# Will this change to a Trainium2 kernel pass its check?

The kernel runs 3 model parts in a row (tinystar, lstm, stablelm) on the 8 cores of one Trainium2 chip. It is written with Tile and Bass and kept as a source tree under src/, which a build step joins into one file. The check builds it, runs it in the instruction-level simulator with the race detector on, and compares the outputs with a reference. The source before the change passes.

## The change

~~~diff
--- a/src/common/stream.py
+++ b/src/common/stream.py
@@ -17,7 +17,7 @@
     def load(self, tile, *parts):
         k, sem = self.k, self.sems[self.loads % DEPTH]
         if self.gate is not None:
-            k.nc.gpsimd.tensor_copy(out=corner(tile[:]), in_=corner(self.gate))
+            k.nc.gpsimd.tensor_copy(out=corner(parts[0][0]), in_=corner(self.gate))
             self.gate = None
         with k.tc.tile_critical(name=f"load{self.loads}", done={(sem, 16 * len(parts)): [tile[:]]}) as section:
             for out, src in parts:
--- a/src/schedule.py
+++ b/src/schedule.py
@@ -8,7 +8,7 @@
 from src.stablelm import inputs as s_inputs, load as s_load, plan as s_plan, project as s_project, qkv as s_qkv, rope, score, soft, value
 from src.stablelm.config import CHUNKS, HELD, K as K_BLOCKS, LOADS, SCORES, TURNS, VALUES
 from src.tinystar import attend, ffn, finish, load as t_load, plan as t_plan, project as t_project, qkv as t_qkv
-from src.tinystar.config import LAYERS, P, RUN
+from src.tinystar.config import LAYERS
 STAGES = ["setup"] + [f"t{i}.{s}" for i in range(LAYERS) for s in ("norm", "qkv", "attend", "proj", "up", "down")]
 STAGES += ["hand"] + [f"l{s}" for s in range(STEPS)] + ["end"]
 def all_spans():
@@ -22,7 +22,6 @@
     x_in = t_load.tokens(k)
     t_load.norms(k)
     t_load.weights(k, 0, "kv")
-    k.stream.hold(x_in[P - RUN :])
     t_load.weights(k, 0, "q")
     t_load.vectors(k)
     with k.exchange.session({f"kv{i}": k.arena.tile(f"t_kv_all{i}")[:] for i in range(LAYERS)}):
@@ -42,7 +41,6 @@
             if layer == 0:
                 for part in ("kv", "q"):
                     t_load.weights(k, 1, part)
-                s_load.weights(k)
                 l_load.input_weight(k)
             else:
                 l_load.weights(k)
@@ -53,7 +51,7 @@
             hT = t_qkv.normed(k, layer, 1)
             ffn.mlp(k, layer, hT, WARM_NORM if layer + 1 < LAYERS else 0)
             if layer == 1:
-                ahead.loads("down", None)
+                ahead.loads("down")
     return finish.rounded(k)
 def lstm(k, y0, y0T, between):
     slots = {n: flat(k.arena.tile(f"l_xT{n[1]}"), 2) for n in ("x1", "x2")}
@@ -66,23 +64,28 @@
         twice = l_start.state(k)
         l_start.own_block(k)
         between.turns("hand")
+        s_load.weights(k, "q", slots["x2"])
         states, banks = [k.arena.tile("l_state0")[:]], l_step.input_parts(k, 0)
         for s in range(STEPS):
             if s == 2:
                 l_project.step_rows(k, 1, states[2])
                 s_inputs.gather(k)
+            if s == 1:
+                s_load.weights(k, "k", states[1])
             l_step.state_part(k, s, banks, states[s])
             mine, twice = l_step.cell(k, s, banks, twice)
             states.append(l_step.spread(k, s, mine))
             between.sends(s, y0)
-            between.loads(s, slots["x3"] if s == HELD else None)
+            if s == HELD:
+                s_load.weights(k, "v", slots["x3"])
+            between.loads(s)
             if s not in (0, 2):
                 l_project.step_rows(k, s - 1, states[s])
             between.first(s)
             if s % PAIR == 1 and s + 1 < STEPS:
                 banks = l_step.input_parts(k, s + 1)
             between.then(s)
-            if s < 2:
+            if s == 0:
                 warm.products(k, WARM_EXCHANGE, 2)
         l_project.step_rows(k, STEPS - 1, states[STEPS])
         between.last()
@@ -96,9 +99,7 @@
             s_load.values(self.k, chunk - CHUNKS)
     def turn(self, chunk):
         s_load.turn(self.k, chunk, self.raw.pop(chunk))
-    def loads(self, s, arrived):
-        if arrived is not None:
-            self.k.stream.hold(arrived)
+    def loads(self, s):
         for chunk in LOADS.get(s, ()):
             self.load(chunk)
     def turns(self, s):
@@ -132,10 +133,11 @@
         self.turns(s)
         if s in SCORES:
             score.past(k, self.ps, self.qd, range(*SCORES[s]))
+        if s == 3:
+            self.p = soft.softmax(k, score.stored(k, self.ps))
         if s == 4:
-            p = soft.softmax(k, score.stored(k, self.ps))
             self.new_ps = value.new_part(k, self.qkv)
-            self.pd, self.ps = value.columns(k, p), value.start(k)
+            self.pd, self.ps = value.columns(k, self.p), value.start(k)
             self.values(s)
         if s == 5:
             s_load.out_weight(k)
--- a/src/stablelm/config.py
+++ b/src/stablelm/config.py
@@ -12,9 +12,9 @@
 CHUNK = 16
 CHUNKS = SEQS // CHUNK
 TURN = 4
-LOADS = {"down": (0, 1), 2: (2, 3, 4, 5, 6, 7), 3: (8, 9, 10, 11, 12), 4: (13, 14, 15)}
-TURNS = {"hand": (0, 1), "qkv": (2, 3, 4), 3: (5, 6), 4: (7,)}
+LOADS = {"down": (0, 1), 2: (2, 3, 4, 5, 6, 7), 3: (8, 9, 10), 4: (11, 12, 13, 14, 15)}
+TURNS = {"hand": (0, 1), "qkv": (2, 3), 3: (4, 5, 6, 7)}
 HELD = 2
-SCORES = {3: (0, 5), 4: (5, 8)}
+SCORES = {3: (0, 8)}
 VALUES = {4: (0, 4), 5: (4, 8)}
 
--- a/src/stablelm/load.py
+++ b/src/stablelm/load.py
@@ -9,10 +9,10 @@
         k.nc.sync.dma_start(out=bias[:, i * OWN_WIDTH : (i + 1) * OWN_WIDTH], in_=k.ins[f"stablelm_b_{name}"].unsqueeze(0))
     for i, name in enumerate(("cos", "sin")):
         k.nc.sync.dma_start(out=turn[:, i * ROT : (i + 1) * ROT], in_=k.ins[f"stablelm_{name}"].to_broadcast([P, ROT]))
-def weights(k):
-    tile = k.arena.tile("s_w_qkv")
-    src = lambda name: k.ins[f"stablelm_w_{name}"].rearrange("(k p) n -> p k n", p=P)
-    k.stream.load(tile, *[(tile[:, :, i * OWN_WIDTH : (i + 1) * OWN_WIDTH], src(name)) for i, name in enumerate("qkv")])
+def weights(k, name, arrived):
+    tile, at = k.arena.tile("s_w_qkv"), "qkv".index(name) * OWN_WIDTH
+    k.stream.hold(arrived)
+    k.stream.load(tile, (tile[:, :, at : at + OWN_WIDTH], k.ins[f"stablelm_w_{name}"].rearrange("(k p) n -> p k n", p=P)))
 def out_weight(k):
     tile = k.arena.tile("s_w_o")
     k.stream.load(tile, (tile[:], k.ins["stablelm_w_o"].rearrange("(k p) n -> p k n", p=P)))
--- a/src/stablelm/plan.py
+++ b/src/stablelm/plan.py
@@ -1,13 +1,13 @@
 from src.common import norm, params
 from src.common.arena import Span
 from src.common.kit import BF16, CORES, F32
-from src.stablelm.config import CHUNK, CHUNKS, HALF, HEAD, HI, K, LO, LOADS, OWN, OWN_WIDTH, P, PAST, ROT, SCORES, SEQS, TURNS
+from src.stablelm.config import CHUNK, CHUNKS, HALF, HEAD, HI, K, LO, LOADS, OWN, OWN_WIDTH, P, PAST, ROT, SEQS, TURNS
 PARAM_ROWS = 2 * K
 BANKS = {"s_params": (6,), "s_norm": (6, 7), "s_qkv": (4,), "s_qT": (6,), "s_scores": (7,), "s_soft": (4,), "s_pT": (7,), "s_new": (6,), "s_values": (4,), "s_out": (4,)}
 def spans():
     out = norm.spans("s", HALF, "l2", "l2") + params.spans("s", PARAM_ROWS, "hand", "hand", "l2")
     out += [
-        Span("s_w_qkv", [P, K, 3 * OWN_WIDTH], BF16, "t0.attend", "l2"),
+        Span("s_w_qkv", [P, K, 3 * OWN_WIDTH], BF16, "hand", "l2"),
         Span("s_w_o", [P, K, OWN_WIDTH], BF16, "l5", "l7"),
         Span("s_b_qkv", [1, 3 * OWN_WIDTH], BF16, "hand", "l2"),
         Span("s_turn", [P, 2 * ROT], BF16, "hand", "l2"),
@@ -19,11 +19,11 @@
         Span("s_q", [P, OWN_WIDTH], BF16, "l3", "l3"),
         Span("s_prod", [P, OWN_WIDTH], F32, "l3", "l3"),
         Span("s_own", [P, OWN], F32, "hand", "l4"),
-        Span("s_qd", [P, SEQS, 2, OWN], BF16, "l3", "l4"),
+        Span("s_qd", [P, SEQS, 2, OWN], BF16, "l3", "l3"),
         Span("s_new", [P, 8, OWN], F32, "l3", "l4"),
-        Span("s_sT", [P, SEQS * OWN], F32, "l4", "l4"),
-        Span("s_p", [P, LO, OWN, HI], BF16, "l4", "l4"),
-        Span("s_e", [P, OWN, LO, HI], F32, "l4", "l4"),
+        Span("s_sT", [P, SEQS * OWN], F32, "l3", "l3"),
+        Span("s_p", [P, LO, OWN, HI], BF16, "l3", "l4"),
+        Span("s_e", [P, OWN, LO, HI], F32, "l3", "l3"),
         Span("s_pd", [P, SEQS, LO, OWN], BF16, "l4", "l5"),
         Span("s_pv", [P, OWN_WIDTH], BF16, "l4", "l4"),
         Span("s_mixT", [P, 2, P], BF16, "l5", "l5"),
@@ -35,7 +35,7 @@
     stage = lambda s: {"down": "t1.down", "hand": "hand", "qkv": "l2"}.get(s, f"l{s}")
     turned = {c: stage(s) for s, chunks in TURNS.items() for c in chunks}
     come = {c: stage(s) for s, chunks in LOADS.items() for c in chunks}
-    out += [Span(f"s_k{i}", [P, CHUNK, LO * HEAD], BF16, turned[i], "l3" if i < SCORES[3][1] else "l4") for i in range(CHUNKS)]
+    out += [Span(f"s_k{i}", [P, CHUNK, LO * HEAD], BF16, turned[i], "l3") for i in range(CHUNKS)]
     out += [Span(f"s_raw{i}", [P, CHUNK, LO * HEAD], BF16, come[i], turned[i]) for i in range(CHUNKS)]
     out += [Span(f"s_v{i}", [P, CHUNK, LO * HEAD], BF16, come[CHUNKS + i], "l5") for i in range(CHUNKS)]
     return out
~~~

## Review

The diff changes the gate copy in src/common/stream.py from the corner of tile to the corner of parts[0][0], and splits the s_w_qkv load into three held loads. This look starts from that hunk: how do hold, the gate copy, the semaphores and the critical section order a load after the tile's earlier accesses?

~~~text
$ cat -n src/common/stream.py | sed -n '1,60p'
1	from src.common.arena import Span
2	from src.common.kit import BF16
3	from src.common.order import behind
4	SLOTS, SLOT_ELEMS = 16, 3072
5	DEPTH = 4
6	def spans(first, last):
7	    return [Span(f"ring{i}", [128, SLOT_ELEMS], BF16, first, last[i]) for i in range(SLOTS)]
8	def corner(ap):
9	    return ap[(slice(0, 1),) * len(ap.shape)]
10	class Stream:
11	    def __init__(self, k):
12	        self.k, self.live, self.gate, self.last = k, {}, None, None
13	        self.slots = self.loads = 0
14	        self.sems = [k.tc.alloc_semaphore(f"stream{i}") for i in range(DEPTH)]
15	    def hold(self, arrived):
16	        self.gate = arrived
17	    def load(self, tile, *parts):
18	        k, sem = self.k, self.sems[self.loads % DEPTH]
19	        if self.gate is not None:
20	            k.nc.gpsimd.tensor_copy(out=corner(tile[:]), in_=corner(self.gate))
21	            self.gate = None
22	        with k.tc.tile_critical(name=f"load{self.loads}", done={(sem, 16 * len(parts)): [tile[:]]}) as section:
23	            for out, src in parts:
24	                k.nc.sync.dma_start(out=out, in_=src).then_inc(sem, 16)
25	        if self.last is not None:
26	            behind(k, section, self.last, "stream order")
27	        self.last = section
28	        self.loads += 1
29	    def ring(self, name, shape, *parts):
30	        tile = self.k.arena.fresh(f"ring{self.slots % SLOTS}", shape, BF16)
31	        self.slots += 1
32	        self.load(tile, *[(tile[:] if cut is None else tile[:, cut], src) for cut, src in parts])
33	        self.live[name] = tile
34	    def take(self, name):
35	        return self.live.pop(name)
~~~

Lines 15-28 of src/common/stream.py show that hold sets one gate for the next load, four semaphores rotate by self.loads, and behind chains each section to the previous one. Which lines of src/ define behind, and which lines hold, load or ring through the stream?

~~~text
$ grep -rnE 'def behind|behind\(|stream\.(load|ring|hold|take)|DEPTH|tile_critical|STAGES|\.hold\(' src
src/tinystar/project.py:19:    w = [k.stream.take(f"o{layer}{half}") for half in range(2)]
src/tinystar/ffn.py:15:    up, down = ([k.stream.take(f"{n}{layer}{c}") for c in range(count)] for n, count in (("up", UPS), ("down", DOWNS)))
src/tinystar/ffn.py:26:    with k.tc.tile_critical(name=f"mlp{layer}", done=done):
src/tinystar/qkv.py:10:    w = k.stream.take(f"kv{layer}")
src/tinystar/qkv.py:20:    w = [k.stream.take(f"q{layer}{half}") for half in range(2)]
src/schedule.py:12:STAGES = ["setup"] + [f"t{i}.{s}" for i in range(LAYERS) for s in ("norm", "qkv", "attend", "proj", "up", "down")]
src/schedule.py:13:STAGES += ["hand"] + [f"l{s}" for s in range(STEPS)] + ["end"]
src/schedule.py:25:    k.stream.hold(x_in[P - RUN :])
src/schedule.py:39:            k.stream.hold(every)
src/schedule.py:101:            self.k.stream.hold(arrived)
src/schedule.py:157:    k.arena = Arena(tc, ctx, all_spans(), STAGES, t_plan.BANKS | l_plan.BANKS | s_plan.BANKS)
src/common/stream.py:5:DEPTH = 4
src/common/stream.py:14:        self.sems = [k.tc.alloc_semaphore(f"stream{i}") for i in range(DEPTH)]
src/common/stream.py:18:        k, sem = self.k, self.sems[self.loads % DEPTH]
src/common/stream.py:22:        with k.tc.tile_critical(name=f"load{self.loads}", done={(sem, 16 * len(parts)): [tile[:]]}) as section:
src/common/stream.py:26:            behind(k, section, self.last, "stream order")
src/common/order.py:5:def behind(k, later, earlier, why):
src/lstm/load.py:7:    k.stream.load(tile, *[(tile[:, :, g, :], view[:, :, g, mine, :].rearrange("p k c n -> p k (c n)")) for g in range(GATES)])
src/stablelm/cache.py:7:    with k.tc.tile_critical(name=f"{name}{chunks[0]}", done=done):
src/stablelm/load.py:15:    k.stream.load(tile, *[(tile[:, :, i * OWN_WIDTH : (i + 1) * OWN_WIDTH], src(name)) for i, name in enumerate("qkv")])
src/stablelm/load.py:18:    k.stream.load(tile, (tile[:], k.ins["stablelm_w_o"].rearrange("(k p) n -> p k n", p=P)))
src/stablelm/load.py:24:    k.stream.load(raw, (raw[:], cache(k, "k", chunk)))
src/stablelm/load.py:33:    k.stream.load(tile, (tile[:], cache(k, "v", chunk)))
~~~

The grep lists src/common/order.py:5 for behind and the stream loads, among them src/stablelm/load.py:15, 18, 24 and 33. How a tile_critical section with done releases the tile, and how overlapping done on one tile is treated, is still unknown. Which lines of lib/concourse define tile_critical and handle its done argument?

~~~text
$ grep -rnE 'tile_critical|done\b.*(sem|tile|crit)|critical.*(done|semaphore)|def add_dep|WAW|write-after' lib/concourse
(library or docs, not printed)
~~~

The grep in lib/concourse pointed, among others, to tile_rust.pyi line 849 for tile_critical and lines 887 and 894 for dependency helpers. The way done is waited on decides the semaphore reuse of stream.py line 18. What does the page at those lines say of when a section starts, what its done values mean and which tile accesses are ordered?

~~~text
$ cat -n lib/concourse/tile_rust.pyi | sed -n '815,894p'
(library or docs, not printed)
~~~

The hunks change the gate from tile to parts[0][0]. The docs may state what done tuples demand of semaphores and of tiles that several sections fill. Which lines of docs/ speak of tile_critical, its done argument and semaphores counted by several sections?

~~~text
$ grep -rnE 'tile_critical|done=' docs
(library or docs, not printed)
~~~

The stub at tile_rust.pyi:849 gives only the signature of tile_critical. The docs grep pointed to programming-models/02-tile.md lines 118 to 160 for sections, which say values count from the entry of a section. What do those lines require of sections that share a semaphore, and how are accesses to a listed tile ordered?

~~~text
$ cat -n docs/trainium-docs/programming-models/02-tile.md | sed -n '118,168p'
(library or docs, not printed)
~~~

Lines 151 to 157 of the page show that an increment on a shared listed semaphore waits for the previous section's count, so sections on stream.py line 18 stay separate, and body instructions wait for earlier work on their tensors. This look follows the lstm hunk: in what order do the new gates, the turns, the scores and the stage marks stand in src/schedule.py?

~~~text
$ cat -n src/schedule.py | sed -n '56,135p'
56	                ahead.loads("down", None)
57	    return finish.rounded(k)
58	def lstm(k, y0, y0T, between):
59	    slots = {n: flat(k.arena.tile(f"l_xT{n[1]}"), 2) for n in ("x1", "x2")}
60	    slots |= {f"state{s}": k.arena.tile(f"l_state{s}")[:] for s in range(1, STEPS + 1)}
61	    slots |= {"x3": k.arena.tile("s_x")[:], "mixT": flat(k.arena.tile("s_mixT_all"), 2)}
62	    slots |= {"y0": finish.buffer(k), "y2": s_project.buffer(k)} | {f"y1{n}": l_project.buffer(k, n) for n in range(len(PARTS))}
63	    with k.exchange.session(slots), by_hand(k, "PE", "DVE", "ACT", "POOL"):
64	        l_start.inputs(k, y0T)
65	        warm.products(k, WARM_INPUT, 2)
66	        twice = l_start.state(k)
67	        l_start.own_block(k)
68	        between.turns("hand")
69	        states, banks = [k.arena.tile("l_state0")[:]], l_step.input_parts(k, 0)
70	        for s in range(STEPS):
71	            if s == 2:
72	                l_project.step_rows(k, 1, states[2])
73	                s_inputs.gather(k)
74	            l_step.state_part(k, s, banks, states[s])
75	            mine, twice = l_step.cell(k, s, banks, twice)
76	            states.append(l_step.spread(k, s, mine))
77	            between.sends(s, y0)
78	            between.loads(s, slots["x3"] if s == HELD else None)
79	            if s not in (0, 2):
80	                l_project.step_rows(k, s - 1, states[s])
81	            between.first(s)
82	            if s % PAIR == 1 and s + 1 < STEPS:
83	                banks = l_step.input_parts(k, s + 1)
84	            between.then(s)
85	            if s < 2:
86	                warm.products(k, WARM_EXCHANGE, 2)
87	        l_project.step_rows(k, STEPS - 1, states[STEPS])
88	        between.last()
89	class Between:
90	    def __init__(self, k):
91	        self.k, self.raw = k, {}
92	    def load(self, chunk):
93	        if chunk < CHUNKS:
94	            self.raw[chunk] = s_load.keys(self.k, chunk)
95	        else:
96	            s_load.values(self.k, chunk - CHUNKS)
97	    def turn(self, chunk):
98	        s_load.turn(self.k, chunk, self.raw.pop(chunk))
99	    def loads(self, s, arrived):
100	        if arrived is not None:
101	            self.k.stream.hold(arrived)
102	        for chunk in LOADS.get(s, ()):
103	            self.load(chunk)
104	    def turns(self, s):
105	        for chunk in TURNS.get(s, ()):
106	            self.turn(chunk)
107	    def sends(self, s, y0):
108	        if s == 3:
109	            finish.send(self.k, y0)
110	        if s == PARTS[0][1] + 1:
111	            l_project.send(self.k, 0)
112	        if s == PARTS[1][1] + 1:
113	            l_project.send(self.k, 1)
114	    def first(self, s):
115	        k = self.k
116	        if s == 2:
117	            warm.products(k, WARM_INPUT, 2)
118	            hT, self.ps = s_qkv.normed(k), s_qkv.start(k)
119	            s_qkv.products(k, self.ps, hT, range(K_BLOCKS))
120	        if s == 5:
121	            self.values(s)
122	            self.mixT = value.mix(k, self.ps, self.new_ps)
123	    def then(self, s):
124	        k = self.k
125	        if s == 2:
126	            self.turns("qkv")
127	            self.qkv = s_qkv.rows(k, self.ps)
128	            rope.turn(k, self.qkv)
129	        if s == 3:
130	            self.qd, self.ps = score.columns(k, self.qkv), score.start(k)
131	            score.new_key(k, self.qkv)
132	        self.turns(s)
133	        if s in SCORES:
134	            score.past(k, self.ps, self.qd, range(*SCORES[s]))
135	        if s == 4:
~~~

Lines 59 to 88 of src/schedule.py show the order before the change, with the x3 hold at HELD; the diff puts the new q gate on slots x2 after own_block and the k gate on states[1]. Hazards now named: a gate reading a slot before its arrival, POOL blocking under by_hand, and s_w_qkv, s_k or s_sT sharing bytes. Where are x1, x2, l_xT and the slots sent and received?

~~~text
$ grep -rnE 'l_xT|"x[123]"|x\{|def (session|gather|spread|own_block|inputs|state|input_parts|by_hand|every|share|send|arrive)|exchange\.|l_state|s_x"|l_x"' src
src/tinystar/mix.py:17:    recip, rows = a.fresh(f"t_recip{pair % 2}"), a.fresh(f"t_mix{pair % 2}")
src/tinystar/plan.py:38:        out += [Span(f"t_p{i}", [P, grid.TOTAL], BF16, FIRST, z), Span(f"t_recip{i}", [P, 2], F32, FIRST, z), Span(f"t_mix{i}", [P, P], BF16, FIRST, z)]
src/tinystar/finish.py:17:def send(k, y0):
src/tinystar/finish.py:18:    k.exchange.to_first("y0", y0[:], lambda core: k.y0[core])
src/tinystar/finish.py:21:    k.exchange.on_first(lambda: k.nc.sync.dma_start(out=view, in_=k.y0.rearrange("c (i j) d -> c i (j d)", i=BLOCKS)))
src/tinystar/qkv.py:17:    return k.exchange.gather(f"kv{layer}", mine[:])
src/tinystar/qkv.py:32:def spread(k, every):
src/schedule.py:28:    with k.exchange.session({f"kv{i}": k.arena.tile(f"t_kv_all{i}")[:] for i in range(LAYERS)}):
src/schedule.py:59:    slots = {n: flat(k.arena.tile(f"l_xT{n[1]}"), 2) for n in ("x1", "x2")}
src/schedule.py:60:    slots |= {f"state{s}": k.arena.tile(f"l_state{s}")[:] for s in range(1, STEPS + 1)}
src/schedule.py:61:    slots |= {"x3": k.arena.tile("s_x")[:], "mixT": flat(k.arena.tile("s_mixT_all"), 2)}
src/schedule.py:63:    with k.exchange.session(slots), by_hand(k, "PE", "DVE", "ACT", "POOL"):
src/schedule.py:69:        states, banks = [k.arena.tile("l_state0")[:]], l_step.input_parts(k, 0)
src/schedule.py:78:            between.loads(s, slots["x3"] if s == HELD else None)
src/schedule.py:107:    def sends(self, s, y0):
src/common/order.py:3:def by_hand(k, *names):
src/common/exchange.py:12:    def session(self, slots):
src/common/exchange.py:17:    def gather(self, name, mine, pattern="R p f -> S p R f"):
src/lstm/step.py:4:def input_parts(k, s):
src/lstm/step.py:20:def state_part(k, s, banks, state):
src/lstm/step.py:44:def spread(k, s, mine):
src/lstm/step.py:45:    return k.exchange.gather(f"state{s + 1}", mine[:])
src/lstm/start.py:5:def inputs(k, y0T):
src/lstm/start.py:6:    k.exchange.gather("x1", y0T[:, 1].rearrange("p k j -> p (k j)"), "R p f -> S p R f")
src/lstm/start.py:7:    k.exchange.gather("x2", y0T[:, 2:4].rearrange("p i k j -> p (i k j)"), "R p f -> S p R f")
src/lstm/start.py:13:        tile = a.tile("l_xT1")[:, :, i, :] if block == 0 else a.tile("l_xT2")[:, :, block - 1, i, :]
src/lstm/start.py:17:def own_block(k):
src/lstm/start.py:20:    k.nc.gpsimd.dma_start(out=own[:, 0], in_=a.tile("l_xT1")[:, :, mine, :].rearrange("p c k j -> p c (k j)"))
src/lstm/start.py:22:        k.nc.gpsimd.dma_start(out=own[:, 1 + i], in_=a.tile("l_xT2")[:, :, i, mine, :].rearrange("p c k j -> p c (k j)"))
src/lstm/start.py:23:def state(k):
src/lstm/start.py:34:    nc.vector.tensor_copy(a.tile("l_state0")[:], ps[:, 0:K, :])
src/lstm/project.py:18:def send(k, part):
src/lstm/project.py:21:    k.exchange.to_first(f"y1{part}", k.arena.tile("l_y1")[:, first:last, :], lambda core: view[core])
src/lstm/project.py:24:    k.exchange.on_first(lambda: k.nc.sync.dma_start(out=k.outs[1][first * SEQS : last * SEQS, :], in_=k.y1[part]))
src/lstm/plan.py:18:        Span("l_xT1", [P, CORES, SOURCE_K, RUN], BF16, HAND, LAST),
src/lstm/plan.py:19:        Span("l_xT2", [P, CORES, 2, SOURCE_K, RUN], BF16, HAND, LAST),
src/lstm/plan.py:25:    out += [Span(f"l_state{s}", [P, K, SEQS], BF16, HAND, used[s]) for s in range(STEPS + 1)]
src/stablelm/score.py:7:def spread(k, out, src):
src/stablelm/inputs.py:4:def gather(k):
src/stablelm/inputs.py:5:    every = k.exchange.gather("x3", k.arena.tile("l_next")[:])
(45 lines in all)
~~~

src/lstm/start.py:6-7 gathers x1 and x2 before own_block, so the q gate is traced after the x2 gather, and step.py:45 gathers state 1 before the k gate. The plan change alters stages named in the spans and leaves the BANKS table of src/stablelm/plan.py alone. How does src/common/arena.py place spans by stage, and who orders the reuse?

~~~text
$ cat -n src/common/arena.py | sed -n '1,80p'
1	import random
2	import concourse.bass as bass
3	from concourse import mybir
4	SBUF_LIMIT = 192 * 1024
5	BANK_BYTES = 2048
6	ALIGN = 64
7	WIDTH = {mybir.dt.float32: 4, mybir.dt.int32: 4, mybir.dt.uint32: 4, mybir.dt.bfloat16: 2}
8	def per_partition(shape, dtype):
9	    n = WIDTH[dtype]
10	    for d in shape[1:]:
11	        n *= d
12	    return n
13	class Span:
14	    def __init__(self, name, shape, dtype, first, last, at=None):
15	        self.name, self.shape, self.dtype = name, list(shape), dtype
16	        self.first, self.last, self.at = first, last, at
17	        self.bytes = -(-per_partition(shape, dtype) // ALIGN) * ALIGN
18	def lay(order, live):
19	    done, found = [], {}
20	    for s in order:
21	        a, b = live[s.name]
22	        at = s.at or 0
23	        for lo, hi in sorted((found[o.name], found[o.name] + o.bytes) for o in done if live[o.name][0] <= b and a <= live[o.name][1]):
24	            if at + s.bytes <= lo:
25	                break
26	            assert s.at is None or hi <= at, f"{s.name} is pinned on used bytes"
27	            at = max(at, hi)
28	        found[s.name] = at
29	        done.append(s)
30	    return found, max(found[s.name] + s.bytes for s in order)
31	def place(spans, stages):
32	    index = {s: i for i, s in enumerate(stages)}
33	    live = {s.name: (index[s.first], index[s.last]) for s in spans}
34	    shake, best = random.Random(1), None
35	    for n in range(400):
36	        weight = {s.name: s.bytes * shake.uniform(1 - n / 400, 1) for s in spans}
37	        found, top = lay(sorted(spans, key=lambda s: (s.at is None, -weight[s.name], live[s.name][0])), live)
38	        best = min(best or (top, found), (top, found), key=lambda x: x[0])
39	        if best[0] <= SBUF_LIMIT:
40	            return best[1]
41	    raise AssertionError(f"the plan takes {best[0]} bytes of a partition, {SBUF_LIMIT} are there")
42	class Arena:
43	    def __init__(self, tc, ctx, spans, stages, banks):
44	        assert len({s.name for s in spans}) == len(spans), "two spans share a name"
45	        self.spans = {s.name: s for s in spans}
46	        self.offsets = place(spans, stages)
47	        self.sbuf = ctx.enter_context(tc.tile_pool(name="arena", bufs=1))
48	        self.psum = ctx.enter_context(tc.tile_pool(name="banks", bufs=1, space=bass.MemoryType.PSUM))
49	        self.made, self.count, self.banks = {}, 0, banks
50	    def tile(self, name):
51	        if name not in self.made:
52	            s = self.spans[name]
53	            self.made[name] = self.sbuf.tile(s.shape, s.dtype, name=name, tag=name, offset=self.offsets[name])
54	        return self.made[name]
55	    def fresh(self, name, shape=None, dtype=None):
56	        s = self.spans[name]
57	        self.count += 1
58	        shape, dtype = shape or s.shape, dtype or s.dtype
59	        assert per_partition(shape, dtype) <= s.bytes, f"{name}: {shape} does not fit"
60	        label = f"{name}_{self.count}"
61	        return self.sbuf.tile(list(shape), dtype, name=label, tag=label, offset=self.offsets[name])
62	    def bank(self, name, shape, dtype=mybir.dt.float32, nth=0):
63	        places = self.banks[name]
64	        number, n = places[nth % len(places)], per_partition(shape, dtype)
65	        assert number * BANK_BYTES + n <= 8 * BANK_BYTES
66	        self.count += 1
67	        label = f"{name}_{self.count}"
68	        return self.psum.tile(list(shape), dtype, name=label, tag=label, offset=number * BANK_BYTES)
~~~

Arena lines 18-27 keep bytes apart by inclusive stages, and 39-41 refuse a plan over 192 KB; but lines 62-68 place banks with no stage check, so bank 4 of s_soft moved to step 3 is open. Which banks do the step's input parts and every other bank user hold, and what sizes apply?

~~~text
$ grep -rnE 'BANKS =|\.bank\(|PAIR =|STEPS =|^(P|LO|HI|OWN|HEAD|PAST|SEQS|HALF|K|OWN_WIDTH)(,.*)? = |P - RUN|PARTS = ' src
src/tinystar/mix.py:9:    bank = a.bank("t_small", [P, 512], nth=pair)
src/tinystar/config.py:1:P = 128
src/tinystar/grid.py:8:    return P - RUN * i
src/tinystar/project.py:20:    ps = k.arena.bank("t_out", [P, WIDTH])
src/tinystar/plan.py:9:BANKS = {
src/tinystar/finish.py:8:    ps = a.bank("t_y0", [P, WIDTH], BF16)
src/tinystar/ffn.py:4:BANKS = 4
src/tinystar/ffn.py:14:    hidT, rows = a.fresh("t_hidT"), a.bank("t_rows", [P, WIDTH])
src/tinystar/ffn.py:16:    ps = [a.bank("t_up", [P, PER, P], nth=b) for b in range(BANKS)]
src/tinystar/attend.py:8:        ps = k.arena.bank("t_scores", [128, cols], nth=3 * pair + b)
src/tinystar/qkv.py:11:    ps = a.bank("t_kv", [P, P])
src/tinystar/qkv.py:21:    ps = a.bank("t_q", [P, KW, P])
src/tinystar/qkv.py:40:    ps = a.bank("t_vT", [P, BLOCKS, CHUNKS, HEAD], BF16)
src/schedule.py:25:    k.stream.hold(x_in[P - RUN :])
src/schedule.py:82:            if s % PAIR == 1 and s + 1 < STEPS:
src/common/params.py:3:P = 128
src/common/params.py:21:        ps = a.bank(f"{group}_params", [P, total], BF16)
src/common/transpose.py:1:P = 128
src/common/norm.py:4:P, STATS = 128, 6
src/common/norm.py:23:    nc, halves = k.nc, [k.arena.bank(f"{prefix}_norm", [P, blocks // 2, P], BF16, nth=n) for n in range(2)]
src/common/warm.py:3:P, COLS = 128, 512
src/common/warm.py:9:    zeros, ps = k.arena.tile("zeros"), k.arena.bank("warm", [P, COLS], nth=place)
src/common/consts.py:3:P = 128
src/lstm/step.py:7:        ps = a.bank("l_gates", [P, len(gates), PAIR * SEQS], nth=b)
src/lstm/config.py:1:P = 128
src/lstm/config.py:3:K = WIDTH // P
src/lstm/config.py:6:PARTS = ((0, 4), (4, 6), (6, 8))
src/lstm/config.py:10:BANKS = ((G, I), (F,), (O,))
src/lstm/config.py:11:PAIR = 2
src/lstm/start.py:25:    ps = a.bank("l_start", [P, K + 2, SEQS], BF16)
src/lstm/project.py:5:    ps = a.bank("l_rows", [SEQS, P])
src/lstm/plan.py:7:BANKS = {"l_gates": (0, 1, 2), "l_rows": (3,), "l_start": (7,)}
src/stablelm/soft.py:6:    ps, new, e, p = a.bank("s_soft", [P, OWN, PAST]), a.tile("s_new"), a.tile("s_e"), a.tile("s_p")
src/stablelm/config.py:1:P = 128
src/stablelm/config.py:2:SEQS, WIDTH, HEADS, HEAD, PAST = 128, 2048, 32, 64, 128
src/stablelm/config.py:3:HALF = WIDTH // 2
src/stablelm/config.py:4:K, KHALF = WIDTH // P, HALF // P
src/stablelm/config.py:5:OWN = HEADS // 8
src/stablelm/config.py:6:OWN_WIDTH = OWN * HEAD
src/stablelm/config.py:7:LO = 4
(50 lines in all)
~~~

The printed lines give l_gates banks 0 to 2, l_rows bank 3 and l_start bank 7, so bank 4 at step 3 meets no step bank; warm's place and the cut-off lines were not shown. Memory at l3 is open, since s_sT, s_e and s_p move there beside the chunks. Which l_ and s_ spans are live at l3?

~~~text
$ grep -rnE 'Span\(f?"(l|s)_|Span\("zeros|^ *used =|^ *(HAND|LAST)\b.* = |^(SOURCE_K|RUN|GATES|STEPS|WIDTH|G, |SEQS|HI)\b.*= |Span\("zeros|"warm"' src
src/tinystar/plan.py:11:    "t_out": (0,), "t_up": (0, 1, 2, 3), "t_rows": (6,), "t_y0": (5,), "warm": (3, 6, 7),
src/common/warm.py:5:    return [Span("zeros", [P, COLS], BF16, first, last)]
src/common/warm.py:9:    zeros, ps = k.arena.tile("zeros"), k.arena.bank("warm", [P, COLS], nth=place)
src/common/arena.py:7:WIDTH = {mybir.dt.float32: 4, mybir.dt.int32: 4, mybir.dt.uint32: 4, mybir.dt.bfloat16: 2}
src/lstm/config.py:2:STEPS, SEQS, WIDTH, GATES = 8, 96, 1024, 4
src/lstm/config.py:8:SOURCE_K = 6
src/lstm/plan.py:10:        Span("l_w_in", [P, K, GATES, P], BF16, "t0.attend", LAST),
src/lstm/plan.py:11:        Span("l_w_back", [P, K, GATES, P], BF16, LOAD, LAST),
src/lstm/plan.py:12:        Span("l_w_o", [P, K, P], BF16, LOAD, LAST),
src/lstm/plan.py:13:        Span("l_b_in", [GATES, P], BF16, LOAD, HAND),
src/lstm/plan.py:14:        Span("l_bias", [P, GATES], F32, HAND, LAST),
src/lstm/plan.py:15:        Span("l_b_o", [1, P], BF16, LOAD, LAST),
src/lstm/plan.py:16:        Span("l_h0", [SEQS, WIDTH], BF16, LOAD, HAND),
src/lstm/plan.py:17:        Span("l_c0", [SEQS, P], BF16, LOAD, HAND),
src/lstm/plan.py:18:        Span("l_xT1", [P, CORES, SOURCE_K, RUN], BF16, HAND, LAST),
src/lstm/plan.py:19:        Span("l_xT2", [P, CORES, 2, SOURCE_K, RUN], BF16, HAND, LAST),
src/lstm/plan.py:20:        Span("l_x_own", [P, ROWS], BF16, HAND, LAST),
src/lstm/plan.py:21:        Span("l_next", [NEXT_ROWS, P], BF16, "l1", "l2"),
src/lstm/plan.py:22:        Span("l_y1", [SEQS, STEPS, P], BF16, HAND, "end"),
src/lstm/plan.py:24:    used = ["l0", "l2"] + [f"l{min(s, STEPS - 1)}" for s in range(2, STEPS + 1)]
src/lstm/plan.py:25:    out += [Span(f"l_state{s}", [P, K, SEQS], BF16, HAND, used[s]) for s in range(STEPS + 1)]
src/lstm/plan.py:26:    out += [Span(f"l_mine{s}", [P, SEQS], BF16, HAND, LAST) for s in range(2)]
src/lstm/plan.py:27:    out += [Span(f"l_cell{s}", [P, SEQS], F32, HAND, LAST) for s in range(2)]
src/lstm/plan.py:28:    out += [Span(f"l_act{s}", [P, 8, SEQS], F32, HAND, LAST) for s in range(2)]
src/stablelm/config.py:2:SEQS, WIDTH, HEADS, HEAD, PAST = 128, 2048, 32, 64, 128
src/stablelm/config.py:8:HI = PAST // LO
src/stablelm/plan.py:10:        Span("s_w_qkv", [P, K, 3 * OWN_WIDTH], BF16, "t0.attend", "l2"),
src/stablelm/plan.py:11:        Span("s_w_o", [P, K, OWN_WIDTH], BF16, "l5", "l7"),
src/stablelm/plan.py:12:        Span("s_b_qkv", [1, 3 * OWN_WIDTH], BF16, "hand", "l2"),
src/stablelm/plan.py:13:        Span("s_turn", [P, 2 * ROT], BF16, "hand", "l2"),
src/stablelm/plan.py:14:        Span("s_x", [P, CORES, P], BF16, "hand", "l2"),
src/stablelm/plan.py:15:        Span("s_x_own", [P, OWN_WIDTH], BF16, "l2", "l7"),
src/stablelm/plan.py:16:        Span("s_hT", [P, K, P], BF16, "l2", "l2"),
src/stablelm/plan.py:17:        Span("s_qkv", [P, 3 * OWN_WIDTH], F32, "l2", "l4"),
src/stablelm/plan.py:18:        Span("s_rot", [P, 4, 2 * OWN, ROT], F32, "l2", "l2"),
src/stablelm/plan.py:19:        Span("s_q", [P, OWN_WIDTH], BF16, "l3", "l3"),
src/stablelm/plan.py:20:        Span("s_prod", [P, OWN_WIDTH], F32, "l3", "l3"),
src/stablelm/plan.py:21:        Span("s_own", [P, OWN], F32, "hand", "l4"),
src/stablelm/plan.py:22:        Span("s_qd", [P, SEQS, 2, OWN], BF16, "l3", "l4"),
src/stablelm/plan.py:23:        Span("s_new", [P, 8, OWN], F32, "l3", "l4"),
(53 lines in all)
~~~

Consts, the y0 tiles, s_mixT_all and RUN were not shown. Open beside memory at l3 are the life of s_qd, cut to l3, and those of s_sT and s_e, moved there from l4. Who uses these tiles and s_p or s_k, and which other spans reach past the hand stage?

~~~text
$ grep -rnE '"s_(e|qd|sT|p)"|f"s_k|self\.qd|Span\(.*("end"|"l[5-7]")|^(RUN|ROWS|NEXT_ROWS|ROT|LAST|FREE)\b.*=|^CORES|Span\(.*, last|(consts|warm|norm|ring|t_plan|stream)\.?[a-z]*spans\(|finish\.spans' src
src/tinystar/peak.py:8:    out = [Span("t_minus", [P, P], BF16, "setup", last)]
src/tinystar/peak.py:11:            Span(f"t_slots{i}", [P, SLOTS, RUNS], BF16, "setup", last),
src/tinystar/peak.py:12:            Span(f"t_top{i}", [P, RUNS], BF16, first, last),
src/tinystar/peak.py:13:            Span(f"t_fold{i}", [P, RUNS], BF16, first, last),
src/tinystar/peak.py:14:            Span(f"t_spread{i}", [P, RUNS, RUN], BF16, "setup", last),
src/tinystar/plan.py:15:    out = norm.spans("t", WIDTH, FIRST, z) + params.spans("t", PARAM_ROWS, a, "t0.norm", z)
src/tinystar/plan.py:33:        Span("t_y0", [P, WIDTH], BF16, END, "l7"),
src/schedule.py:15:    return consts.spans("setup", "end") + warm.spans("setup", "l2") + stream.spans("setup", RING_LAST) + t_plan.spans() + l_plan.spans() + s_plan.spans()
src/schedule.py:130:            self.qd, self.ps = score.columns(k, self.qkv), score.start(k)
src/schedule.py:134:            score.past(k, self.ps, self.qd, range(*SCORES[s]))
src/common/params.py:7:        Span(f"{group}_cols", [P, count], F32, first, last),
src/common/norm.py:7:        Span(f"{prefix}_stats", [P, 8, STATS], F32, first, last),
src/common/norm.py:8:        Span(f"{prefix}_moments", [P, 4], F32, first, last),
src/common/norm.py:9:        Span(f"{prefix}_unit", [P, width], BF16, first, last),
src/common/warm.py:5:    return [Span("zeros", [P, COLS], BF16, first, last)]
src/common/kit.py:8:CORES = 8
src/common/stream.py:7:    return [Span(f"ring{i}", [128, SLOT_ELEMS], BF16, first, last[i]) for i in range(SLOTS)]
src/common/consts.py:6:        Span("ident_f32", [P, P], F32, first, last),
src/common/consts.py:7:        Span("ident", [P, P], BF16, first, last),
src/common/consts.py:8:        Span("ones", [1, P], BF16, first, last),
src/common/consts.py:9:        Span("minus_half", [P, 1], F32, first, last),
src/lstm/config.py:4:ROWS = STEPS * SEQS
src/lstm/config.py:7:NEXT_ROWS = 128
src/lstm/plan.py:22:        Span("l_y1", [SEQS, STEPS, P], BF16, HAND, "end"),
src/stablelm/soft.py:6:    ps, new, e, p = a.bank("s_soft", [P, OWN, PAST]), a.tile("s_new"), a.tile("s_e"), a.tile("s_p")
src/stablelm/config.py:10:ROT = 8
src/stablelm/score.py:18:    q, qd = a.tile("s_q"), a.tile("s_qd")
src/stablelm/score.py:29:    tile = lambda chunk: k.arena.tile(f"s_k{chunk}")
src/stablelm/score.py:39:    sT = k.arena.tile("s_sT")
src/stablelm/plan.py:8:    out = norm.spans("s", HALF, "l2", "l2") + params.spans("s", PARAM_ROWS, "hand", "hand", "l2")
src/stablelm/plan.py:11:        Span("s_w_o", [P, K, OWN_WIDTH], BF16, "l5", "l7"),
src/stablelm/plan.py:15:        Span("s_x_own", [P, OWN_WIDTH], BF16, "l2", "l7"),
src/stablelm/plan.py:22:        Span("s_qd", [P, SEQS, 2, OWN], BF16, "l3", "l4"),
src/stablelm/plan.py:24:        Span("s_sT", [P, SEQS * OWN], F32, "l4", "l4"),
src/stablelm/plan.py:25:        Span("s_p", [P, LO, OWN, HI], BF16, "l4", "l4"),
src/stablelm/plan.py:26:        Span("s_e", [P, OWN, LO, HI], F32, "l4", "l4"),
src/stablelm/plan.py:27:        Span("s_pd", [P, SEQS, LO, OWN], BF16, "l4", "l5"),
src/stablelm/plan.py:29:        Span("s_mixT", [P, 2, P], BF16, "l5", "l5"),
src/stablelm/plan.py:30:        Span("s_mix_half", [P, 2, P], F32, "l5", "l5"),
src/stablelm/plan.py:31:        Span("s_odd", [HEAD, SEQS, OWN], F32, "l5", "l5"),
(45 lines in all)
~~~

score.py:18-39 and soft.py:6 fetch s_qd, s_k, s_sT and s_e, and the matching calls now stand in step 3; other uses by passed value were not shown. RUN, the s_mixT_all span and ring ends were also not shown. Question for the check: does the changed kernel build and match the reference, with memory at l3 still the heaviest open risk?

## Verdict

1. The change loads s_w_qkv in three held parts, moves scores and softmax to step 3, and drops the first hold.
2. Gate: stream.py:20 wrote the tile's corner, which for parts k and v would be a q element already loaded. The corner of parts[0][0] lies in the columns that the same DMA overwrites, and 02-tile.md:153 makes that DMA wait for the copy. Closed.
3. Semaphores: the four rotate (stream.py:18); 02-tile.md:157 makes an increment wait for the previous section's count. Closed.
4. Gate sources: start.py:7 gathers x2 before the q gate, step.py:45 gathers state 1 before the k gate, schedule.py:73 gathers x3 before the v gate. Each wait points backward in traced order, so a cycle is unlikely; order.py and exchange.py were not read, so this stays open in part.
5. Banks: s_soft on 4 meets neither l_gates (0, 1, 2), l_rows (3) nor l_start (7). Closed against the step.
6. Lives: arena.py:23 separates inclusive stages. The l3 chunk count stays 15 (before 7 k, 3 raw, 5 v; after 8, 4, 3), and s_sT 2048, s_p 1024 and s_e 2048 add 5120 bytes. The 192 KB limit likely holds, but the packing was not worked out: open, and the heaviest risk. Later uses of s_qd and s_e through passed values were not read either.
7. Weighed together, the changed kernel likely passes.

Forecast: passes.

## The check

~~~text
tile_stack_tinystar_lstm_stablelm.py: 40 modules, 1297 lines
Relative error of output 0 in the simulator: 4.514e-03
Relative error of output 1 in the simulator: 4.790e-03
Relative error of output 2 in the simulator: 5.901e-03
1 passed
~~~

## What the pass rests on

The changed kernel passed with relative errors from 4.514e-03 to 5.901e-03, but the run did not show which bound those errors were held to. Had the gate copy in stream.py:20 kept to the tile's corner, the k and v gates would have left one foreign q element. What limit or input scale do the lines of src/ or the log name for such errors?

~~~text
$ grep -rnE 'error|toler|passed|limit' check.log
(not printed)
~~~

The log is being searched for the error limit beside this. The diff shortened s_k lives in src/stablelm/plan.py and moved turns 4 and 7 into step 3, so the spans there decide which chunks share bytes. What do lines 28 to 45 now say of the lives of s_k, s_raw and s_v?

~~~text
$ cat -n src/stablelm/plan.py | sed -n '8,45p'
8	    out = norm.spans("s", HALF, "l2", "l2") + params.spans("s", PARAM_ROWS, "hand", "hand", "l2")
9	    out += [
10	        Span("s_w_qkv", [P, K, 3 * OWN_WIDTH], BF16, "hand", "l2"),
11	        Span("s_w_o", [P, K, OWN_WIDTH], BF16, "l5", "l7"),
12	        Span("s_b_qkv", [1, 3 * OWN_WIDTH], BF16, "hand", "l2"),
13	        Span("s_turn", [P, 2 * ROT], BF16, "hand", "l2"),
14	        Span("s_x", [P, CORES, P], BF16, "hand", "l2"),
15	        Span("s_x_own", [P, OWN_WIDTH], BF16, "l2", "l7"),
16	        Span("s_hT", [P, K, P], BF16, "l2", "l2"),
17	        Span("s_qkv", [P, 3 * OWN_WIDTH], F32, "l2", "l4"),
18	        Span("s_rot", [P, 4, 2 * OWN, ROT], F32, "l2", "l2"),
19	        Span("s_q", [P, OWN_WIDTH], BF16, "l3", "l3"),
20	        Span("s_prod", [P, OWN_WIDTH], F32, "l3", "l3"),
21	        Span("s_own", [P, OWN], F32, "hand", "l4"),
22	        Span("s_qd", [P, SEQS, 2, OWN], BF16, "l3", "l3"),
23	        Span("s_new", [P, 8, OWN], F32, "l3", "l4"),
24	        Span("s_sT", [P, SEQS * OWN], F32, "l3", "l3"),
25	        Span("s_p", [P, LO, OWN, HI], BF16, "l3", "l4"),
26	        Span("s_e", [P, OWN, LO, HI], F32, "l3", "l3"),
27	        Span("s_pd", [P, SEQS, LO, OWN], BF16, "l4", "l5"),
28	        Span("s_pv", [P, OWN_WIDTH], BF16, "l4", "l4"),
29	        Span("s_mixT", [P, 2, P], BF16, "l5", "l5"),
30	        Span("s_mix_half", [P, 2, P], F32, "l5", "l5"),
31	        Span("s_odd", [HEAD, SEQS, OWN], F32, "l5", "l5"),
32	        Span("s_mixT_all", [P, CORES, 2, P], BF16, "hand", "l7"),
33	        Span("s_y2", [P, OWN_WIDTH], BF16, "l7", "end"),
34	    ]
35	    stage = lambda s: {"down": "t1.down", "hand": "hand", "qkv": "l2"}.get(s, f"l{s}")
36	    turned = {c: stage(s) for s, chunks in TURNS.items() for c in chunks}
37	    come = {c: stage(s) for s, chunks in LOADS.items() for c in chunks}
38	    out += [Span(f"s_k{i}", [P, CHUNK, LO * HEAD], BF16, turned[i], "l3") for i in range(CHUNKS)]
39	    out += [Span(f"s_raw{i}", [P, CHUNK, LO * HEAD], BF16, come[i], turned[i]) for i in range(CHUNKS)]
40	    out += [Span(f"s_v{i}", [P, CHUNK, LO * HEAD], BF16, come[CHUNKS + i], "l5") for i in range(CHUNKS)]
41	    return out
~~~

The plan's spans are being read beside this. The s_sT and s_qd lives also turn on what score.py does in step 3, where score.past and score.stored are called. Which tiles do score.columns, past and stored read and write, and on which engines does src/stablelm/score.py put them?

~~~text
$ cat -n src/stablelm/score.py | sed -n '1,50p'
1	from src.common.kit import ALU, AX, BF16
2	from src.stablelm import cache
3	from src.stablelm.config import CHUNK, CHUNKS, HEAD, HI, LO, OWN, OWN_WIDTH, P, PAIR, SEQS
4	def own_heads(k):
5	    ident = k.consts.ident_f32[:].rearrange("p (h x) -> p h x", h=OWN)
6	    k.nc.vector.tensor_reduce(out=k.arena.tile("s_own")[:], in_=ident, axis=AX.X, op=ALU.add)
7	def spread(k, out, src):
8	    b, n = out.shape[1], out.shape[2]
9	    own = k.arena.tile("s_own")[:].unsqueeze(1).unsqueeze(1).to_broadcast([P, b, n, OWN])
10	    k.nc.vector.tensor_tensor(out=out, in0=src.rearrange("p n b -> p b n").unsqueeze(3).to_broadcast([P, b, n, OWN]), in1=own, op=ALU.mult)
11	def new_key(k, qkv):
12	    nc, a = k.nc, k.arena
13	    prod = a.tile("s_prod")
14	    nc.vector.tensor_tensor(out=prod[:], in0=qkv[:, 0:OWN_WIDTH], in1=qkv[:, OWN_WIDTH : 2 * OWN_WIDTH], op=ALU.mult)
15	    nc.vector.tensor_reduce(out=a.tile("s_new")[:, 0, :], in_=prod[:].rearrange("p (h e) -> p h e", e=HEAD), axis=AX.X, op=ALU.add)
16	def columns(k, qkv):
17	    nc, a = k.nc, k.arena
18	    q, qd = a.tile("s_q"), a.tile("s_qd")
19	    nc.vector.tensor_copy(q[:], qkv[:, 0:OWN_WIDTH])
20	    ps = a.bank("s_qT", [P, 2, SEQS], BF16)
21	    halves = q[:].rearrange("p (f two) -> p two f", two=2)
22	    for par in range(2):
23	        nc.tensor.transpose(ps[:, par, :], halves[:, par, :], k.consts.ident[:])
24	    spread(k, qd[:], ps[:])
25	    return qd
26	def start(k):
27	    return k.arena.bank("s_scores", [P, SEQS, OWN])
28	def past(k, ps, qd, chunks):
29	    tile = lambda chunk: k.arena.tile(f"s_k{chunk}")
30	    def products(chunk):
31	        keys = tile(chunk)[:].rearrange("p b (l two) -> p b two l", two=2)
32	        for b in range(CHUNK):
33	            s = chunk * CHUNK + b
34	            for par in range(2):
35	                last = k.nc.tensor.matmul(ps[:, s, :], lhsT=keys[:, b, par, :], rhs=qd[:, s, par, :], start=par == 0, stop=par == 1)
36	        return last
37	    cache.run(k, "s_scores", chunks, tile, products, ps, qd)
38	def stored(k, ps):
39	    sT = k.arena.tile("s_sT")
40	    k.nc.vector.tensor_copy(sT[:].rearrange("p (b h) -> p b h", h=OWN), ps[:])
41	    return sT
~~~

score.py:28-37 reads all eight s_k tiles in one call of cache.run, and plan.py:38 keeps each of them to l3 for it. If a key's life ended earlier, arena.py:18-27 could give its bytes to another tile. What do the docs say happens when a placed tile overlaps one still in use?

~~~text
$ grep -rnE 'offset=|overlap.*(tile|pool|release)|released.*(slot|tile)|waiting for tile slot' docs/trainium-docs/programming-models/02-tile.md
(library or docs, not printed)
~~~

Line 48 of 02-tile.md answers: where tiles placed with offset= overlap, the first write to one waits for the last use of the tiles written there before it. Only the s_k lives on plan.py:38 are altered here, to end at the turn. Does the check still accept the kernel when keys may share bytes with raw chunks loaded later?

Line 38 of src/stablelm/plan.py keeps the bytes of every turned key through l3, where score.past now reads all eight chunks in one call. With the life ended at the turn, arena.py:23 may place raw chunks of step 2 on the bytes of s_k0 or s_k1. The first write of such a raw tile then waits for the scores to read the key, while the one score.past call that reads the key is written after the turn of that raw tile, under by_hand, and also reads the key turned from it. So Tile's scheduler likely refuses the build.

~~~diff
--- a/src/stablelm/plan.py
+++ b/src/stablelm/plan.py
@@ -35,7 +35,7 @@
     stage = lambda s: {"down": "t1.down", "hand": "hand", "qkv": "l2"}.get(s, f"l{s}")
     turned = {c: stage(s) for s, chunks in TURNS.items() for c in chunks}
     come = {c: stage(s) for s, chunks in LOADS.items() for c in chunks}
-    out += [Span(f"s_k{i}", [P, CHUNK, LO * HEAD], BF16, turned[i], "l3") for i in range(CHUNKS)]
+    out += [Span(f"s_k{i}", [P, CHUNK, LO * HEAD], BF16, turned[i], turned[i]) for i in range(CHUNKS)]
     out += [Span(f"s_raw{i}", [P, CHUNK, LO * HEAD], BF16, come[i], turned[i]) for i in range(CHUNKS)]
     out += [Span(f"s_v{i}", [P, CHUNK, LO * HEAD], BF16, come[CHUNKS + i], "l5") for i in range(CHUNKS)]
     return out
~~~

Deadlock at the build: Tile's scheduler likely reports a core waiting for a tile slot, with a raw key chunk of step 2 waiting for the release of an earlier turned key.

~~~text
tile_stack_tinystar_lstm_stablelm.py: 40 modules, 1297 lines
E   concourse.bass_interp.DeadlockException: Deadlock detected!
E   Tile s_raw2_2404 (needed by I-4661, InstRemoteWaitInc from src/common/stream.py:22) is waiting for a slot of tag 's_raw2' (without tag= or offset=, a tile's tag is its name) of pool 'arena' (bufs=1); live tiles on the bytes of that tag's free slots: s_k0_2090.
E   Tile s_raw3_2409 (needed by I-4666, InstRemoteWaitInc from src/common/stream.py:22) is waiting for a slot of tag 's_raw3' (without tag= or offset=, a tile's tag is its name) of pool 'arena' (bufs=1); live tiles on the bytes of that tag's free slots: s_k1_2095.
E   Tile s_v7_3211 (needed by I-4740, InstRemoteWaitInc from src/common/stream.py:22) is waiting for a slot of tag 's_v7' (without tag= or offset=, a tile's tag is its name) of pool 'arena' (bufs=1); live tiles on the bytes of that tag's free slots: s_raw4_2414.
E   If tiles on the same bytes must be live at the same time, give one of them other bytes, for example with offset= or a larger ring window.
Core 0 deadlocked waiting for tile slot s_raw2_2404 (space=SB, bytes=1048576, tag=Some("s_raw2_arena_99")) in I-4661
Core 0 deadlocked waiting for tile slot s_raw3_2409 (space=SB, bytes=1048576, tag=Some("s_raw3_arena_99")) in I-4666
Core 0 deadlocked waiting for tile slot s_v7_3211 (space=SB, bytes=1048576, tag=Some("s_v7_arena_99")) in I-4740
(cores stuck: [0]; every core's waits and its program are in check.log)
1 failed
~~~

## Why

In src/stablelm/plan.py line 38, each s_k span lasts through l3, where one score.past call over SCORES (0, 8) reads all eight keys, so the arena places no other span live in those stages on their bytes. The run that ended each span at its turn bears this out: the build deadlocked, with s_raw2 and s_raw3 waiting for bytes on which s_k0 and s_k1 were live. That call is written after the turns of chunks 2 and 3 and also reads their keys; the runs do not isolate which of these closed the loop, nor the gate copy, the stream semaphores or the softmax. To carry away: with every s_k span reaching the stage of the score.past call that reads it, the kernel passed; with s_k0 to s_k3 ending at their turns, the build deadlocked.

Read before the verdict: src/common/stream.py:1-60, lib/concourse/tile_rust.pyi:815-894, docs/trainium-docs/programming-models/02-tile.md:118-168, src/schedule.py:56-135, src/common/arena.py:1-80.
